# Will this change to a Trainium2 kernel pass its check?

The kernel runs 3 model parts in a row (aimv2, helium, llama1b) on the 8 cores of one Trainium2 chip. It is written with Tile and Bass and kept as a source tree under src/, which a build step joins into one file. The check builds it, runs it in the instruction-level simulator with the race detector on, and compares the outputs with a reference. The source before the change passes.

## The change

~~~diff
--- a/src/common/arena.py
+++ b/src/common/arena.py
@@ -20,12 +20,12 @@
     rows=(0, 1, 2, 3), q=4, k=5, v=6, table=7,
     scores=(0, 1, 2, 3), weights=(4, 7), mix=(5, 6), project=(7, 1, 2, 3),
     gate=(4, 4, 6, 4), up=(5, 5, 7, 5), hidden=(0, 1), down=((6, 7), (2, 3), (2, 3), (2, 3)),
-    fold=(2, 6, 2, 0), out=(2, 3, 0, 3),
+    fold=(2, 6, 2, 0), out=(2, 3, 3, 3),
 )
 HELIUM = SimpleNamespace(
     norm=(1, 0), raw=(6, 6, 4), swapped=(7, 7, 5), scores=((6, 7), (6, 7), (4, 5)), weights=(0, 1), project=(2, 6, 7),
 )
-LLAMA1B = SimpleNamespace(chain=3, qkv=2, past=2, values=2, keys=(2, 3, 4, 5))
+LLAMA1B = SimpleNamespace(chain=3, qkv=2, past=2, values=2, keys=(6, 7, 4, 5))
 class Arena:
     def __init__(self, nc, stack):
         self.nc = nc
--- a/src/helium/loads.py
+++ b/src/helium/loads.py
@@ -13,8 +13,7 @@
     k.stream.load("load_angles", loads)
 def load_front(k, b, after):
     low, high = rows(k, b, 0), rows(k, b, 1)
-    k.stream.load("load_helium", low[:1] + high, after=after)
-    k.stream.load("load_helium_kv", low[1:], queue="scalar", after=after)
+    k.stream.load("load_helium", [low[0], low[1], high[0], low[2], high[1], high[2]], after=after)
 def load_back(k, b, after):
     src = k.ins["helium_w_o"][:, :].rearrange("(k p) c -> p k c", p=P)
     k.stream.load("load_helium_o", pieces(b.wo, b.wo[:], src, 8), after=after)
--- a/src/schedule.py
+++ b/src/schedule.py
@@ -96,23 +96,21 @@
         (turn, a, 3), (rotate, b, 0), (own, a, b, 0), (warm, 4, 3),
         (scores, b, 0, 0), (scores, b, 0, 1), (fold, a, 2), (send_z, a, 2), (warm, 4, 3), (divide, b, 0, 0), (weights, b, 0, 0, dve), (warm, 4, 1),
         (divide, b, 0, 1), (weights, b, 0, 1, dve), (warm, 4, 1), *mix(0),
-        (down, a, 3, dve, act), (send_down, a, 3), (a_up.squares, a, 0, act), (up, a, 0, 0), (a_fold.rows, a, 1),
-        (sq, a, b, 1, dve), (products, a, b, 1, 0), (sums, b, 1), (roots, b, 1), (products, a, b, 1, 1), (rounded, b, 1), (values, b, 1),
-        (a_up.sums, a, 0), (a_up.roots, a, 0),
+        (down, a, 3, dve, act), (send_down, a, 3), (a_up.squares, a, 0, act), (up, a, 0, 0), keys[0], (a_up.sums, a, 0), (a_up.roots, a, 0),
+        (up, a, 0, 1), (a_up.activate, a, 0), keys[1], (a_fold.rows, a, 1), (turn, a, 0), (warm, 3, 1),
         (h_project.run, b, 0), (l_loads.load_front, c, [b.mixR[0]]), (l_loads.load_cache, c, "k", [1], [b.mixR[0]]),
-        (swap, b, 1), (l_enter.pick, b, c), (l_enter.send, c), (table, b, 1), (rotate, b, 1), (own, a, b, 1),
-        (scores, b, 1, 0), (scores, b, 1, 1), keys[0], (fold, a, 3), (send_z, a, 3), keys[1], (up, a, 0, 1), (a_fold.rows, a, 2),
-        (l_enter.gain, c), (l_loads.load_cache, c, "v", [0, 1], [c.xR]), (l_loads.load_back, c, [c.xR]),
-        (divide, b, 1, 0), (divide, b, 1, 1), (l_qkv.products, c, 0), (l_enter.sums, c), (l_enter.roots, c), (a_up.activate, a, 0),
-        (l_qkv.tables, c), (l_qkv.scale_tables, c), (l_qkv.products, c, 1),
-        (l_qkv.rotate, c), (weights, b, 1, 0, act), (weights, b, 1, 1, act), keys[2], keys[3],
-        (l_scores.spread, c), *mix(1), (turn, a, 0), (a_fold.rows, a, 3), (outputs.send_first, a, b), (l_scores.scores, c), (sq, a, b, 2, dve),
+        (sq, a, b, 1, dve), (l_enter.pick, b, c), (l_enter.send, c), (products, a, b, 1, 0), (sums, b, 1), (roots, b, 1), (products, a, b, 1, 1),
+        (rounded, b, 1), (values, b, 1), (fold, a, 3), (send_z, a, 3), (swap, b, 1), (table, b, 1), keys[2], (a_fold.rows, a, 2),
+        (l_enter.gain, c), (l_loads.load_cache, c, "v", [0, 1], [c.xR]), (l_loads.load_back, c, [c.xR]), (rotate, b, 1), (own, a, b, 1),
+        (l_qkv.products, c, 0), (l_enter.sums, c), (l_enter.roots, c), (l_qkv.tables, c), (l_qkv.scale_tables, c), (l_qkv.products, c, 1),
+        (l_qkv.rotate, c), keys[3], (scores, b, 1, 0), (scores, b, 1, 1),
+        (l_scores.spread, c), (a_fold.rows, a, 3), (outputs.send_first, a, b), (warm, 2, 2), (l_scores.scores, c), (sq, a, b, 2, dve),
         (l_scores.exponents, c), (products, a, b, 2, 0), (sums, b, 2), (roots, b, 2), (products, a, b, 2, 1), (l_scores.divide, c), (rounded, b, 2),
         (l_mix.turn, c), (table, b, 2), (swap, b, 2), (values, b, 2),
-        (l_mix.values, c), (rotate, b, 2), (own, a, b, 2), (warm, 6, 2), (l_mix.lift, c), (l_mix.send, c),
-        (scores, b, 2, 0), (scores, b, 2, 1), (down, a, 0, dve, act), (send_down, a, 0), (divide, b, 2, 0), (divide, b, 2, 1),
-        (weights, b, 2, 0, dve), (weights, b, 2, 1, act), *mix(2), (outputs.store_first, a, b), (l_project.run, b, c), (h_project.run, b, 1), (fold, a, 0),
-        (a_fold.rows, a, 0), (warm, 3, 2), (h_project.run, b, 2),
+        (l_mix.values, c), (rotate, b, 2), (own, a, b, 2), (divide, b, 1, 0), (divide, b, 1, 1), (warm, 6, 2), (l_mix.lift, c), (l_mix.send, c),
+        (scores, b, 2, 0), (scores, b, 2, 1), (weights, b, 1, 0, dve), (weights, b, 1, 1, act), *mix(1), (divide, b, 2, 0), (divide, b, 2, 1),
+        (down, a, 0, dve, act), (send_down, a, 0), (weights, b, 2, 0, dve), (weights, b, 2, 1, act), *mix(2), (outputs.store_first, a, b),
+        (l_project.run, b, c), (h_project.run, b, 1), (fold, a, 0), (a_fold.rows, a, 0), (warm, 3, 2), (h_project.run, b, 2),
         (outputs.send_last, a, b, c), (outputs.store_last, a, b, c),
     ]
 
~~~

## Review

The change moves PSUM bank numbers, regroups the Helium loads and reorders the schedule. Which banks does src/common/arena.py assign, and how does the Arena class place and release tiles?

~~~text
$ cat -n src/common/arena.py | sed -n '1,80p'
1	from types import SimpleNamespace
2	from src.common.types import BF16, F32, P
3	SLAB = 207 * 1024
4	BANKS = 8
5	K = 1024
6	ENTRY, ENTRY_KEYS, ENTRY_END = 0, 16 * K, 24 * K
7	WEIGHTS1, WEIGHTS1_END = 24 * K, 49 * K
8	WORK1, WORK1_END = 49 * K, 88 * K
9	SOFTMAX1 = WORK1
10	HEADS1 = WORK1 + 8 * K
11	HIDDEN1, HIDDEN1_END = WORK1 + 12 * K, WORK1 + 12 * K + 7040
12	DOWN1 = WORK1_END - 11 * K
13	WEIGHTS2, WEIGHTS2_END = 88 * K, 112 * K
14	TWIN2, TWIN2_END = WEIGHTS2 + 8 * K, WEIGHTS2 + 16 * K
15	WORK2, WORK2_END = 112 * K, 132 * K
16	CONSTS, CONSTS_END = 132 * K, 136 * K
17	RECEIVE, RECEIVE_END = 136 * K, 206 * K
18	assert RECEIVE_END <= SLAB
19	AIMV2 = SimpleNamespace(
20	    rows=(0, 1, 2, 3), q=4, k=5, v=6, table=7,
21	    scores=(0, 1, 2, 3), weights=(4, 7), mix=(5, 6), project=(7, 1, 2, 3),
22	    gate=(4, 4, 6, 4), up=(5, 5, 7, 5), hidden=(0, 1), down=((6, 7), (2, 3), (2, 3), (2, 3)),
23	    fold=(2, 6, 2, 0), out=(2, 3, 0, 3),
24	)
25	HELIUM = SimpleNamespace(
26	    norm=(1, 0), raw=(6, 6, 4), swapped=(7, 7, 5), scores=((6, 7), (6, 7), (4, 5)), weights=(0, 1), project=(2, 6, 7),
27	)
28	LLAMA1B = SimpleNamespace(chain=3, qkv=2, past=2, values=2, keys=(2, 3, 4, 5))
29	class Arena:
30	    def __init__(self, nc, stack):
31	        self.nc = nc
32	        self.slab = stack.enter_context(nc.sbuf_tensor("slab", [P, SLAB // 2], BF16))
33	        self.base = nc.sbuf_base - SLAB
34	        self.bank = [stack.enter_context(nc.psum_tensor(f"bank{i}", [P, 512], F32)) for i in range(BANKS)]
35	        self.used = {}
36	    def place(self, name, shape, dtype, at, end=SLAB):
37	        size = 2 if dtype == BF16 else 4
38	        for n in shape[1:]:
39	            size *= n
40	        assert at % 64 == 0 and at + size <= end, (name, at, size, end)
41	        tensor = self.nc.alloc_sbuf_tensor_at(name, list(shape), dtype, offset=self.base + at)
42	        self.used[name] = (at, at + size)
43	        return tensor, -(-(at + size) // 64) * 64
44	    def lay(self, places, at, end, prefix=""):
45	        out = {}
46	        for name, (shape, dtype) in places.items():
47	            out[name], at = self.place(prefix + name, shape, dtype, at, end)
48	        return out, at
49	def wide(bank):
50	    return bank.bitcast(BF16)
~~~

Banks are plain indices into eight PSUM tensors, and src/common/arena.py places SBUF by fixed offsets without any release, so lifetimes must come from elsewhere. What does src/schedule.py hold before the changed block, and which helper forms a_up?

~~~text
$ cat -n src/schedule.py | sed -n '1,80p'
1	from contextlib import ExitStack
2	from src import outputs
3	from src.aimv2 import attention as a_att
4	from src.aimv2 import fold as a_fold
5	from src.aimv2 import loads as a_loads
6	from src.aimv2 import mlp_down as a_down
7	from src.aimv2 import mlp_up as a_up
8	from src.aimv2 import norm as a_norm
9	from src.aimv2 import plan as a_plan
10	from src.aimv2 import project as a_project
11	from src.aimv2 import qkv as a_qkv
12	from src.common import arena, consts, exchange, gains
13	from src.common.core import Core
14	from src.common.play import CUT, play
15	from src.common.warm import warm
16	from src.helium import attention as h_att
17	from src.helium import loads as h_loads
18	from src.helium import norm as h_norm
19	from src.helium import plan as h_plan
20	from src.helium import project as h_project
21	from src.helium import qkv as h_qkv
22	from src.helium import weights as h_weights
23	from src.llama1b import cache as l_cache
24	from src.llama1b import enter as l_enter
25	from src.llama1b import loads as l_loads
26	from src.llama1b import mix as l_mix
27	from src.llama1b import plan as l_plan
28	from src.llama1b import project as l_project
29	from src.llama1b import qkv as l_qkv
30	from src.llama1b import scores as l_scores
31	def run(tc, ins, outs):
32	    with ExitStack() as stack:
33	        k = Core(tc, ins, outs, stack)
34	        a = a_plan.Plan(k.arena)
35	        b = h_plan.Plan(k.arena, a.receive_end)
36	        c = l_plan.Plan(k.arena, b.work_end, b.receive_end)
37	        k.gains = gains.Gains(k.arena, k.consts.end, arena.CONSTS_END)
38	        with exchange.opened(tc, a.received + b.received + c.received, 32) as k.exchange, tc.manual_schedule():
39	            play(k, "enter", enter(k, a, b, c))
40	            play(k, "aimv2", aimv2(k, a, b, c))
41	            play(k, "helium", helium(k, a, b, c))
42	def enter(k, a, b, c):
43	    dve = k.dve
44	    turn, copy, squares = a_norm.turn, a_norm.copy, a_norm.squares
45	    return [
46	        (a_loads.load_entry, a),
47	        (consts.first,), CUT,
48	        (a_loads.load_index,), (a_loads.load_mlp, a), (h_loads.load_angles, b),
49	        (warm, 7, 4), (turn, a, 0), (copy, a, 0, dve), (squares, a, 0), (warm, 7, 3), CUT,
50	        (gains.turn, 7, 1), CUT,
51	        (turn, a, 1), (copy, a, 1, dve), (squares, a, 1), (turn, a, 2), (copy, a, 2, dve), (squares, a, 2),
52	        (turn, a, 3), (copy, a, 3, dve), (squares, a, 3), (warm, 7, 1), (a_norm.roots, a), (l_loads.load_cache, c, "k", [0], []),
53	        (a_loads.load_own, a),
54	        (consts.rest,), (h_weights.constants, b), CUT,
55	    ]
56	def aimv2(k, a, b, c):
57	    act, dve = k.act, k.dve
58	    scores, exponents, weights, copy, mix, send_mix = a_att.scores, a_att.exponents, a_att.weights, a_att.copy, a_att.mix, a_att.send
59	    project, send_x1 = a_project.run, a_project.send
60	    gain = lambda lane, w, tiles: (a_up.gains, a, lane, w, tiles)
61	    scale = lambda lane, half, tiles: (h_weights.scale, b, lane, half, tiles)
62	    sq, up, sums, roots = a_up.squares, a_up.products, a_up.sums, a_up.roots
63	    activate, turn, down, send_down = a_up.activate, a_up.turn, a_down.run, a_down.send
64	    queries, keys, values = a_qkv.copy_queries, a_qkv.copy_keys, a_qkv.copy_values
65	    return [
66	        (a_qkv.gains_qk, a), (a_qkv.gains_v, a), (a_norm.diagonals, a), (a_qkv.products_qk, a),
67	        (a_qkv.products_v, a, range(6)), (queries, a, 1, 1), (keys, a), (queries, a, 2, 2),
68	        (scores, a, 1), (a_qkv.products_v, a, (6, 7)), (scores, a, 2), (scores, a, 3), (exponents, a, 1), (values, a),
69	        (queries, a, 0, 1), (scores, a, 0), (exponents, a, 2),
70	        (warm, 4, 2), (weights, a, 1), (exponents, a, 3), (warm, 5, 2), (copy, a, 1, dve), (mix, a, 1), (send_mix, a, 1),
71	        (weights, a, 2), (warm, 6, 1), (copy, a, 2, act), (exponents, a, 0), (mix, a, 2), (send_mix, a, 2),
72	        (weights, a, 3), (warm, 5, 2), (copy, a, 3, dve), (mix, a, 3), (send_mix, a, 3),
73	        (gains.turn, 4, 2), (weights, a, 0), (warm, 6, 1), (copy, a, 0, act), (warm, 4, 3),
74	        (project, a, 1), (send_x1, a, 1), gain(dve, a.wg, range(3)), (mix, a, 0),
75	        (project, a, 2), (send_x1, a, 2), (send_mix, a, 0), gain(dve, a.wg, range(3, 8)), gain(act, a.wu, range(2)),
76	        (project, a, 3), (send_x1, a, 3), gain(dve, a.wu, range(4, 8)), gain(act, a.wu, range(2, 4)), (warm, 4, 6),
77	        (sq, a, 1, dve), (h_loads.load_front, b, [a.x1R[1]]),
78	        (up, a, 1, 0), (sums, a, 1), (roots, a, 1), (up, a, 1, 1), (activate, a, 1),
79	        (up, a, 2, 0), (sq, a, 2, dve), (turn, a, 1), (h_weights.twice, b), (sums, a, 2), (roots, a, 2), (warm, 2, 1),
80	        (down, a, 1, dve, act), (send_down, a, 1),
~~~

src/schedule.py imports Core from src/common/core.py. How does it order accesses to the banks, and does it raise at build time?

~~~text
$ cat -n src/common/core.py | sed -n '1,80p'
1	from src.common.arena import Arena
2	from src.common.consts import Consts
3	from src.common.lanes import Lanes
4	from src.common.stream import Stream
5	class Core(Lanes):
6	    def __init__(self, tc, ins, outs, stack):
7	        super().__init__(tc)
8	        self.nc, self.ins, self.outs = tc.nc, ins, outs
9	        self.arena = Arena(tc.nc, stack)
10	        self.bank = self.arena.bank
11	        self.consts = Consts(self.arena, self.touched)
12	        self.stream = Stream(tc)
13	        self.exchange = None
14	        self.held, self.busy = {}, set()
15	    def take(self, lane, *names):
16	        self.wait_for(lane, *names)
17	        for name in names:
18	            if isinstance(name, int):
19	                assert name not in self.busy, f"bank {name} is still in use"
20	                self.busy.add(name)
21	    def wait_for(self, lane, *names):
22	        assert not self.busy & set(names), f"of banks {names} one is still in use"
23	        lane.wait(*(self.held.get(name) for name in names))
24	    def give(self, mark, *names):
25	        for name in names:
26	            self.held[name] = mark
27	            self.busy.discard(name)
28	        return mark
~~~

src/schedule.py imports play and CUT from src/common/play.py. How does play turn the ordered list of steps into sections?

~~~text
$ cat -n src/common/play.py | sed -n '1,70p'
1	CUT = "cut"
2	OUTSIDE = ("send", "store", "load")
3	def play(k, name, steps):
4	    inside, count = [], 0
5	    def flush():
6	        nonlocal count
7	        if inside:
8	            with k.section(f"{name}{count}"):
9	                for fn, *args in inside:
10	                    fn(k, *args)
11	            inside.clear()
12	            count += 1
13	    for step in steps:
14	        if step == CUT:
15	            flush()
16	        elif step[0].__name__.split("__")[-1].startswith(OUTSIDE):
17	            flush()
18	            step[0](k, *step[1:])
19	        else:
20	            inside.append(step)
21	    flush()
~~~

take asserts at build time that a bank is not busy, and play cuts sections at each send, store or load step. How do Lanes, section, wait and touched set and check marks across sections?

~~~text
$ cat -n src/common/lanes.py | sed -n '1,80p'
1	from contextlib import contextmanager
2	from dataclasses import dataclass
3	@dataclass(frozen=True)
4	class Mark:
5	    lane: "Lane"
6	    section: int
7	    n: int
8	def flat(marks):
9	    for m in marks:
10	        if isinstance(m, tuple):
11	            yield from flat(m)
12	        elif m is not None:
13	            yield m
14	class Lane:
15	    def __init__(self, tc, engine, name):
16	        self.engine, self.sem = engine, tc.alloc_semaphore(name)
17	        self.n, self.section, self.done = 0, 0, None
18	    def begin(self, section, done):
19	        self.n, self.section, self.done = 0, section, done
20	    def add(self, inst):
21	        inst.then_inc(self.sem, 1)
22	        self.n += 1
23	        return Mark(self, self.section, self.n)
24	    def wait(self, *marks):
25	        last = {}
26	        for m in flat(marks):
27	            if m.section == self.section and m.n > last.get(m.lane.sem.num, m).n - 1:
28	                last[m.lane.sem.num] = m
29	        for m in last.values():
30	            self.engine.wait_ge(m.lane.sem, m.n)
31	    def over(self, *tensors):
32	        self.done.setdefault((self.sem, self.n), []).extend(t[:] for t in tensors)
33	class Lanes:
34	    def __init__(self, tc):
35	        nc = tc.nc
36	        self.tc, self.sections = tc, 0
37	        self.touched = {}
38	        self.pe = Lane(tc, nc.tensor, "pe")
39	        self.act = Lane(tc, nc.scalar, "act")
40	        self.dve = Lane(tc, nc.vector, "dve")
41	        self.pool = Lane(tc, nc.gpsimd, "pool")
42	        self.all = (self.pe, self.act, self.dve, self.pool)
43	    @contextmanager
44	    def section(self, name):
45	        self.sections += 1
46	        self.touched.clear()
47	        done = {}
48	        for lane in self.all:
49	            lane.begin(self.sections, done)
50	        with self.tc.tile_critical(name=name, done=done):
51	            yield
52	            for lane in self.all:
53	                if lane.n:
54	                    lane.over(*self.touched.values())
~~~

The schedule moves the Helium attention steps, which src/schedule.py imports as h_att. How do scores, divide, weights, mix and send in src/helium/attention.py take and give slots and banks?

~~~text
$ cat -n src/helium/attention.py | sed -n '1,60p'
1	from src.common import attention
2	from src.common.arena import HELIUM
3	from src.common.types import P
4	from src.helium.config import HEADS
5	def slot(t, h):
6	    return (t * HEADS + h) % 3
7	def scores(k, b, t, h):
8	    nc, number, i, keys = k.nc, HELIUM.scores[t][h], t * HEADS + h, (t + 1) * P
9	    bank = k.bank[number]
10	    k.take(k.pe, number)
11	    k.pe.wait(b.at["rotated", t])
12	    nc.tensor.matmul(bank[:, 0:keys], b.qkT[:, h, t * P : keys], b.qkT[:, HEADS, 0:keys], start=True, stop=False)
13	    n = k.pe.add(nc.tensor.matmul(bank[:, t * P : keys], k.consts.ident[:], k.consts.causal[:], start=False, stop=True))
14	    k.pe.over(b.qkT)
15	    k.take(k.act, ("P", slot(t, h)))
16	    scale = (b.rq[t], b.at["scale", t], b.shift[i])
17	    b.at["powered", i] = attention.exponents(k, number, keys, b.nmax[i], b.P[slot(t, h)], b.rsum[i], n, scale)
18	    k.act.over(b.rq[t])
19	def divide(k, b, t, h):
20	    i = t * HEADS + h
21	    b.at["divided", i] = attention.divide(k, (t + 1) * P, b.P[slot(t, h)], b.rsum[i], b.rinv[i], b.at["powered", i])
22	def weights(k, b, t, h, lane):
23	    number, i, keys, s = HELIUM.weights[h], t * HEADS + h, (t + 1) * P, slot(t, h)
24	    n = attention.turn(k, number, keys, b.P[s], b.at.get(("divided", i)))
25	    k.give(n, ("P", s))
26	    k.take(lane, ("PT", s))
27	    b.at["copied", i] = attention.copy(k, number, keys, b.PT[s], n, lane)
28	def mix(k, b, t, h):
29	    number, i, s = HELIUM.scores[t][h], t * HEADS + h, slot(t, h)
30	    bank = k.bank[number]
31	    n = attention.mix(k, number, (t + 1) * P, b.v, b.PT[s], b.at["copied", i], b.at["scaled", t])
32	    k.give(n, ("PT", s))
33	    k.act.wait(n)
34	    k.give(k.act.add(k.nc.scalar.copy(b.mixs[t][:, h, :], bank[:, 0:P])), number)
35	    k.act.over(bank, b.mixs[t])
36	def send(k, b, t):
37	    k.exchange.gather(b.mixR[t][:], b.mixs[t][:], "R p h c -> S p R h c")
~~~

src/helium/attention.py line 6 gives three P slots, so (1,0) and (2,1) both get slot 2, and the new order runs scores of (2,1) ahead of weights of (1,0). The change also puts the up steps of tile 0, which use banks 4 and 5, ahead of other work. How do products, sums, roots, activate and turn in src/aimv2/mlp_up.py take and give banks?

~~~text
$ cat -n src/aimv2/mlp_up.py | sed -n '1,80p'
1	from src.aimv2.config import EPS, GAIN_M, HID, HIDDEN, KT, STAT, turn_of
2	from src.common import matmul, norms
3	from src.common.arena import AIMV2, wide
4	from src.common.types import ACT, ALU, P
5	GATE, UP, TURN = AIMV2.gate, AIMV2.up, AIMV2.hidden
6	def gains(k, p, lane, w, tiles):
7	    for i in tiles:
8	        g = k.consts.gains1[:, GAIN_M + i : GAIN_M + i + 1]
9	        if lane is k.act:
10	            n = lane.add(k.nc.scalar.activation(w[:, i, :], w[:, i, :], ACT.Copy, scale=g))
11	        else:
12	            n = lane.add(lane.engine.tensor_scalar(w[:, i, :], w[:, i, :], g, None, ALU.mult))
13	        p.at["gained", id(w), i] = n
14	    lane.over(w)
15	def squares(k, p, t, lane):
16	    p.at["squared", t] = norms.square(k, lane, p.sq[t][:], p.x1R[t][:])
17	    lane.over(p.x1R[t], p.sq[t])
18	def products(k, p, t, part):
19	    nc, i = k.nc, turn_of(t) % 2
20	    gate, up = k.bank[GATE[t]], k.bank[UP[t]]
21	    if part == 0:
22	        k.take(k.pe, GATE[t], UP[t])
23	    for j in range(part * KT // 2, (part + 1) * KT // 2):
24	        one = dict(start=j == 0, stop=j == KT - 1)
25	        k.pe.wait(p.at.get(("gained", id(p.wg), j)), p.at.get(("gained", id(p.wu), j)))
26	        nc.tensor.matmul(gate[:, 0:HIDDEN], p.x1R[t][:, j, :], p.wg[:, j, :], **one)
27	        inst = nc.tensor.matmul(up[:, 0:HIDDEN], p.x1R[t][:, j, :], p.wu[:, j, :], **one)
28	    p.at["multiplied", t] = k.pe.add(inst)
29	    k.pe.over(p.x1R[t], p.wg, p.wu, gate, up)
30	def sums(k, p, t):
31	    p.at["summed", t] = norms.sums(k, TURN[turn_of(t) % 2], p.sq[t], STAT, p.at["squared", t])
32	def roots(k, p, t):
33	    n = norms.root(k, TURN[turn_of(t) % 2], p.mean[t], p.rh[t], 4 * EPS, p.at["summed", t])
34	    p.at["rooted", t] = n
35	    k.dve.wait(n)
36	    p.at["halved", t] = k.dve.add(k.nc.vector.scalar_tensor_tensor(p.c[t][:], p.rh[t][:], 2.0, p.rh[t][:], ALU.mult, ALU.mult))
37	    k.dve.over(p.rh[t], p.c[t])
38	def activate(k, p, t):
39	    nc, i = k.nc, turn_of(t) % 2
40	    gate, up = k.bank[GATE[t]], k.bank[UP[t]]
41	    k.take(k.act, ("tanh", i))
42	    k.act.wait(p.at["multiplied", t], p.at["rooted", t])
43	    n = k.act.add(nc.scalar.activation(p.tanh[i][:], gate[:, 0:HIDDEN], ACT.Tanh, scale=p.rh[t][:]))
44	    k.act.over(p.rh[t])
45	    k.take(k.dve, ("gate", i), ("hid", i))
46	    k.dve.wait(n)
47	    n = k.dve.add(nc.vector.scalar_tensor_tensor(p.gate[i][:], p.tanh[i][:], 1.0, gate[:, 0:HIDDEN], ALU.add, ALU.mult))
48	    k.give(n, GATE[t], ("tanh", i))
49	    k.dve.over(gate, p.tanh[i])
50	    k.dve.wait(n, p.at["halved", t])
51	    n = k.dve.add(nc.vector.scalar_tensor_tensor(p.hid[i][:], up[:, 0:HIDDEN], p.c[t][:], p.gate[i][:], ALU.mult, ALU.mult))
52	    p.at["hidden", t] = k.give(n, UP[t], ("gate", i))
53	    k.dve.over(up, p.gate[i], p.c[t], p.hid[i])
54	def turn(k, p, t):
55	    nc, i = k.nc, turn_of(t) % 2
56	    bank = k.bank[TURN[i]]
57	    out = wide(bank)[:, 0 : 3 * P].rearrange("p (j c) -> p j c", j=3)
58	    k.take(k.pe, TURN[i])
59	    k.pe.wait(p.at["hidden", t])
60	    n = k.pe.add(matmul.turn_blocks(nc, out, p.hid[i], k.consts.ident, HID))
61	    k.give(n, ("hid", i))
62	    k.pe.over(p.hid[i])
63	    k.act.wait(n)
64	    k.act.add(nc.scalar.copy(p.hidT[t][:, 0:2, :], out[:, 0:2, :]))
65	    p.at["turned", t] = k.give(k.act.add(nc.scalar.copy(p.hidT[t][0:96, 2, :], out[0:96, 2, :])), TURN[i])
66	    k.act.over(bank, p.hidT[t])
~~~

sums and roots in src/aimv2/mlp_up.py call norms helper code not yet read. How does src/common/norms.py take and give banks in sums and root?

~~~text
$ cat -n src/common/norms.py | sed -n '1,60p'
1	from src.common import matmul
2	from src.common.types import ACT, ALU
3	def square_rows(nc, junk, ssq, x, width):
4	    return nc.scalar.activation(junk, x, ACT.Square, scale=width**-0.5, accum_out=ssq)
5	def square_rows_with_eps(nc, junk, mean, x, width, eps):
6	    return nc.vector.tensor_tensor_reduce(junk, x, x, 1.0 / width, eps, ALU.mult, ALU.add, mean)
7	def add_eps(engine, out, mean, eps):
8	    return engine.tensor_scalar(out, mean, eps, None, ALU.add)
9	def inverse_root(k, r, shifted):
10	    exponent = k.consts.exponent[0 : r.shape[0], 0 : r.shape[1]]
11	    return k.nc.gpsimd.tensor_tensor(r, shifted, exponent, ALU.pow)
12	def scale_rows(nc, engine, out, x, r):
13	    return engine.tensor_scalar(out, x, r, None, ALU.mult)
14	def square(k, lane, sq, x):
15	    if lane is k.act:
16	        return lane.add(k.nc.scalar.activation(sq, x, ACT.Square))
17	    return lane.add(k.nc.vector.tensor_tensor(sq, x, x, ALU.mult))
18	def sums(k, number, sq, stat, squared):
19	    bank, column, rows = k.bank[number], k.consts.stat[:, stat : stat + 1], sq.shape[2]
20	    k.take(k.pe, number)
21	    k.pe.wait(squared)
22	    n = k.pe.add(matmul.accumulate(k.nc, bank[0:rows, 0:1], [(sq[:, j, :], column) for j in range(sq.shape[1])]))
23	    k.pe.over(sq, bank)
24	    return n
25	def root(k, number, mean, r, eps, summed):
26	    bank, rows = k.bank[number], mean.shape[0]
27	    k.dve.wait(summed)
28	    n = k.give(k.dve.add(add_eps(k.nc.vector, mean[:], bank[0:rows, 0:1], eps)), number)
29	    k.dve.over(bank)
30	    k.pool.wait(n)
31	    n = k.pool.add(inverse_root(k, r[:], mean[:]))
32	    k.pool.over(mean, r)
33	    return n
~~~

The new order runs keys[0] earlier, ahead of the second half of up for tile 0, and src/schedule.py imports the Llama plan from src/llama1b/plan.py. Which offsets do the Llama tiles get, and whose bytes lie there?

~~~text
$ cat -n src/llama1b/plan.py | sed -n '1,80p'
1	from src.common import arena
2	from src.common.places import Places, per
3	from src.common.types import BF16, CORES, F32, P
4	from src.llama1b.config import HEAD, HEADS, KT, OUT, PAIRS, PAST, QUARTERS, ROWS, SEQS, TILES
5	CACHE = {
6	    **per(2, "kc", [P, SEQS // 2, TILES, HEAD], BF16),
7	    "vc": ([P, SEQS, TILES, HEAD], BF16),
8	    "keysT": ([P, PAIRS, PAST], BF16),
9	}
10	FRONT_A = {"wq": ([P, KT, HEADS * HEAD], BF16)}
11	FRONT_B = {"wkv": ([P, CORES, 2, 2, HEAD], BF16)}
12	BACK = {"wo": ([P, KT, OUT], BF16)}
13	EARLY = {
14	    "cosn": ([SEQS, 32], BF16),
15	    "sinn": ([SEQS, 32], BF16),
16	    "xs": ([P, 2, SEQS], BF16),
17	    "ownT": ([SEQS, QUARTERS, P], BF16),
18	    "mixq": ([P, QUARTERS, HEAD], BF16),
19	    "trigr": ([SEQS, 2, 2, 32], F32),
20	}
21	TURN_A = {"turnA": ([SEQS, HEADS + 1, HEAD], F32), "vnew": ([SEQS, HEAD], BF16)}
22	TURN_B = {"turnB": ([SEQS, HEADS + 1, HEAD], F32), "knew": ([P, SEQS], BF16)}
23	TURNED = {"turned": ([SEQS, HEADS + 1, HEAD], BF16)}
24	SPREAD = {
25	    "spread": ([P, PAIRS * (ROWS + 8)], BF16),
26	    "trig": ([SEQS, 2, 2, 32], F32),
27	}
28	TAIL = {
29	    "sq": ([P, KT, SEQS], BF16),
30	    "xg": ([P, KT, SEQS], BF16),
31	    "weights": ([ROWS, PAST + SEQS], BF16),
32	    "weightsT": ([P, TILES, ROWS], BF16),
33	    "mixs": ([P, 2, SEQS], BF16),
34	    "ys": ([SEQS, OUT], BF16),
35	    "mean": ([SEQS, 1], F32),
36	    "r": ([SEQS, 1], F32),
37	    "nmax": ([ROWS, 3], F32),
38	    "rsum": ([ROWS, 3], F32),
39	    "rinv": ([ROWS, 1], F32),
40	}
41	RECEIVE = {"xR": ([P, CORES, 2, SEQS], BF16), "mixR": ([P, CORES, 2, SEQS], BF16), "yN": ([SEQS, CORES, OUT], BF16)}
42	class Plan(Places):
43	    def __init__(self, arena_, work_at, receive_at):
44	        super().__init__(arena_, "l_")
45	        self.at = {}
46	        self.lay(CACHE, arena.ENTRY, arena.ENTRY_END)
47	        self.lay(FRONT_A, arena.TWIN2, arena.TWIN2_END)
48	        self.lay(SPREAD, self.lay(FRONT_B, arena.WEIGHTS1, arena.WEIGHTS1 + 4 * arena.K), arena.WEIGHTS1 + 6 * arena.K)
49	        self.lay(BACK, arena.RECEIVE, arena.RECEIVE + 8 * arena.K)
50	        self.lay(EARLY, work_at, arena.WORK2_END)
51	        rows = arena.HIDDEN1
52	        self.lay(TURN_A, rows, rows + 1408)
53	        self.lay(TURN_B, rows + 2 * 1408, rows + 3 * 1408)
54	        self.lay(TURNED, rows + 4 * 1408, rows + 4 * 1408 + 704)
55	        self.lay(TAIL, self.receive(RECEIVE, receive_at, arena.RECEIVE_END), arena.SLAB)
~~~

src/schedule.py also imports the AIMV2 plan. Where does src/aimv2/plan.py place wg, wu, hid, hidT and sq, which the reordered tile 0 steps use?

~~~text
$ cat -n src/aimv2/plan.py | sed -n '1,80p'
1	from src.aimv2.config import HIDDEN, KT, PARTS, STEP, TILES, TOKENS
2	from src.common import arena
3	from src.common.places import Places, per
4	from src.common.types import BF16, CORES, F32, P
5	ENTRY = {
6	    **per(TILES, "x", [P, KT * P], BF16),
7	    **per(2, "junk", [P, KT * P], BF16),
8	    "diag": ([P, 2, TILES, P], BF16),
9	    "table": ([P, TOKENS], F32),
10	}
11	TURNED = {"hT": ([P, KT, TOKENS], BF16)}
12	SQUARES = per(TILES, "sq", [P, KT, P], BF16)
13	WEIGHTS = {
14	    **per(PARTS, "w1", [P, 2, STEP, P], BF16),
15	    "w1v": ([P, KT, P], BF16),
16	    "wo": ([P, KT, P], BF16),
17	    "wg": ([P, KT, HIDDEN], BF16),
18	    "wu": ([P, KT, HIDDEN], BF16),
19	    "wd": ([P, 3, KT * P], BF16),
20	}
21	SOFTMAX = {**per(TILES, "P", [P, TOKENS], BF16), **per(TILES, "PT", [P, TILES, P], BF16)}
22	HEADS = {
23	    "qT": ([P, TOKENS], BF16),
24	    "kT": ([P, TOKENS], BF16),
25	    "v": ([P, TILES, P], BF16),
26	}
27	ROWS = {
28	    **per(2, "tanh", [P, HIDDEN], F32),
29	    **per(2, "gate", [P, HIDDEN], F32),
30	    **per(2, "hid", [P, HIDDEN], BF16),
31	}
32	WORK = {
33	    "xs": ([P, TILES, P], BF16),
34	    **per(TILES, "mixs", [P, P], BF16),
35	    **per(TILES, "x1f", [P, P], F32),
36	    **per(TILES, "x1s", [P, P], BF16),
37	    **per(TILES, "ys", [P, P], BF16),
38	    **per(TILES, "yn", [P, P], BF16),
39	    "ssq": ([P, TILES], F32),
40	    "r": ([P, TILES], F32),
41	    "high": ([P, TILES], BF16),
42	    "low": ([P, TILES], F32),
43	    **per(TILES, "nmax", [P, 1], F32),
44	    **per(TILES, "rsum", [P, 1], F32),
45	    **per(TILES, "rinv", [P, 1], F32),
46	    **per(TILES, "mean", [P, 1], F32),
47	    **per(TILES, "rh", [P, 1], F32),
48	    **per(TILES, "c", [P, 1], F32),
49	}
50	DOWN = {**per(TILES, "dns", [P, KT, P], BF16), **per(TILES, "hidT", [P, 3, P], BF16)}
51	RECEIVE = {
52	    **per(TILES, "mixR", [P, CORES, P], BF16),
53	    **per(TILES, "x1R", [P, CORES, P], BF16),
54	    **per(TILES, "dnR", [P, CORES, P], BF16),
55	    **per(TILES - 1, "zR", [P, CORES, P], BF16),
56	    **per(TILES, "yN", [P, CORES, P], BF16),
57	}
58	class Plan(Places):
59	    def __init__(self, arena_):
60	        super().__init__(arena_, "a_")
61	        self.at = {}
62	        self.lay(ENTRY, arena.ENTRY, arena.ENTRY_KEYS)
63	        self.lay(TURNED, arena.ENTRY_KEYS, arena.ENTRY_END)
64	        self.lay(SQUARES, arena.ENTRY_KEYS, arena.ENTRY_END)
65	        self.lay(WEIGHTS, arena.WEIGHTS1, arena.WEIGHTS1_END)
66	        self.lay(SOFTMAX, arena.SOFTMAX1, arena.HEADS1)
67	        self.lay(HEADS, arena.HEADS1, arena.HIDDEN1)
68	        self.lay(ROWS, arena.HIDDEN1, arena.HIDDEN1_END)
69	        self.lay(WORK, arena.HIDDEN1_END, arena.DOWN1)
70	        self.lay(DOWN, arena.DOWN1, arena.WORK1_END)
71	        self.receive_end = self.receive(RECEIVE, arena.RECEIVE, arena.RECEIVE_END)
~~~

src/llama1b/plan.py line 46 lays kc, vc and keysT from ENTRY, and src/aimv2/plan.py line 64 lays sq at ENTRY_KEYS, which may be the same bytes. Which pairs does each step of src/llama1b/cache.py write in keysT, on which lane?

~~~text
$ cat -n src/llama1b/cache.py | sed -n '1,45p'
1	from src.common.arena import LLAMA1B, wide
2	from src.common.types import P
3	from src.llama1b.config import HEAD, PAIRS, SEQS, TILES
4	BANKS = LLAMA1B.keys
5	def turn(k, c, first, number, lane, copy):
6	    nc, bank, half = k.nc, k.bank[number], c.kc[first // (PAIRS // 2)]
7	    k.take(k.pe, number)
8	    out = wide(bank)[:].rearrange("p (j t c) -> p j t c", j=2, t=TILES)
9	    for j in range(2):
10	        for t in range(TILES):
11	            for s in range(2):
12	                keys = half[:, (2 * (first + j) + s) % (SEQS // 2), t, :]
13	                inst = nc.tensor.transpose(out[s * HEAD : (s + 1) * HEAD, j, t, :], keys, k.consts.ident[:])
14	    n = k.pe.add(inst)
15	    k.pe.over(half)
16	    lane.wait(n)
17	    dst = c.keysT[:, first : first + 2, :].rearrange("p j (t c) -> p j t c", t=TILES)
18	    c.at["keys", first] = k.give(lane.add(copy(dst, out)), number)
19	    lane.over(bank, c.keysT)
20	def steps(k, c):
21	    act, dve = (k.act, k.nc.scalar.copy), (k.dve, k.nc.vector.tensor_copy)
22	    return [(turn, c, 2 * i, BANKS[i], *(act, dve)[i % 2]) for i in range(4)]
~~~

The sizes of kc, vc and keysT depend on SEQS, TILES, HEAD, PAIRS and PAST. What values do the config files give these names?

~~~text
$ grep -rnE '^(SEQS|TILES|HEAD|PAIRS|PAST|KT|P|HEADS|HIDDEN|CORES|P, |ORDER|def turn_of)|    return \(t|turn_of\(t\):|class Places|def lay|def receive|QUARTERS =|P = |CORES =' src
src/aimv2/config.py:2:TILES = TOKENS // 128
src/aimv2/config.py:3:ORDER = (1, 2, 3, 0)
src/aimv2/config.py:4:KT = WIDTH // 128
src/aimv2/config.py:5:PARTS, STEP = 2, 4
src/aimv2/config.py:11:def turn_of(t):
src/aimv2/plan.py:22:HEADS = {
src/common/arena.py:10:HEADS1 = WORK1 + 8 * K
src/common/arena.py:11:HIDDEN1, HIDDEN1_END = WORK1 + 12 * K, WORK1 + 12 * K + 7040
src/common/arena.py:44:    def lay(self, places, at, end, prefix=""):
src/common/gains.py:8:PARTS, STEP, PAIRS = 2, 4, 8
src/common/consts.py:5:PLACES = {
src/common/places.py:3:class Places:
src/common/places.py:6:    def lay(self, places, at, end):
src/common/places.py:14:    def receive(self, places, at, end):
src/common/types.py:8:P = 128
src/common/types.py:9:CORES = 8
src/llama1b/config.py:1:SEQS, WIDTH, HEAD, HEADS, PAST = 16, 2048, 64, 4, 512
src/llama1b/config.py:2:KT = 16
src/llama1b/config.py:3:TILES = PAST // 128
src/llama1b/config.py:4:PAIRS = SEQS // 2
src/llama1b/config.py:5:QUARTERS = 4
src/helium/config.py:2:TILES = TOKENS // 128
src/helium/config.py:3:KT = 8
src/helium/attention.py:6:    return (t * HEADS + h) % 3
~~~

The last lines showed keys[0] copying to keysT pairs 0 and 1 on act, and the sizes. kc is 2 x 8*4*64*2 = 8192, vc 16*4*64*2 = 8192, so keysT starts at 16384, equal to ENTRY_KEYS, where AIMV2 sq starts. Does the simulator report the unordered read of sq tile 0, the P slot, or something else?

## Verdict

1. The change moves keys[0] ahead of a_up.sums for tile 0, and scores of (2,0) and (2,1) ahead of weights of (1,0).
2. keysT pairs 0 and 1 take 2*512*2 = 2048 bytes from 16384; AIMV2 sq tile 0 takes 8*128*2 = 2048 bytes from 16384 (llama1b/plan.py 46, aimv2/plan.py 64). Before, sums preceded keys[0] in an earlier section. Now both lie in one section: PE sums waits for the act square (norms.py 20-21), and the act copy waits for the PE key transposes, which stand before sums (cache.py 14-18). Nothing orders the act write with the PE read. This likely fires first.
3. P slot 2 serves (1,0) and (2,1) (helium/attention.py 6). Line 15 waits for an earlier give of the slot in the same section (core.py 23, lanes.py 27); the give of (1,0) comes later, so exponents on act overwrite P[2] with no order against the turn of (1,0). Before, weights of (1,0) came first. This likely fires too.
4. Banks: keys[2] and keys[3] use 4 and 5 after activate gives them.
5. Open: the lowering of load_front's queue merge was not read; the gather order, banks of unread files and outputs.py were not closed. They weigh less, likely harmless.
6. Outcome: data race, likely reported at the sq tile 0 bytes.

Forecast: data race.

## The check

~~~text
tile_stack_aimv2_helium_llama1b.py: 45 modules, 1637 lines
E   concourse.bass_interp.WorkerRaceCondition: Worker process crashed during simulation: 1 (exit code 1), 2 (exit code 1), 3 (exit code 1), 4 (exit code 1), 5 (exit code 1), 6 (exit code 1), 7 (exit code 1), 8 (exit code 1)
E   Worker 1 raised bass_rust.RaceCondition: Single-core race (core 0)
E   WRITE(timed_kernel/l_keysT_297) without proper synchronization with prior op READ(timed_kernel/a_sq0_116) which is PE instruction #450, but this WRITE is only synchronized with PE instructions through #449.
E   Prior Instruction I-1508 :  PE Matmult wait:S[dve]>=118 out=[dt.float32@bank1_set:[[512, 128], [1, 1]]] in=[dt.bfloat16@timed_kernel/stat_101_set:[[4, 128], [1, 1]], dt.bfloat16@timed_kernel/a_sq0_116_set:[[1024, 128], [1, 128]]] start_tensor_calc=True stop_tensor_calc=False tile_size=(128, 128) tile_position=(0, 0)  layer=timed_kernel
E   Current Instruction I-1506 : ACT TensorCopy wait:S[pe]>=89 out=[dt.bfloat16@timed_kernel/l_keysT_297_set:[[4096, 128], [1, 1024]]] in=[dt.bfloat16@bank6_set:[[1024, 128], [1, 1024]]]  update:S[act]++1 layer=timed_kernel
E   Prior READ AP: PhysicalAccessPattern(ap=[[1024, 128], [1, 128]], offset=0, dtype=dt.bfloat16, dynamic_ap_info=None, memref='timed_kernel/a_sq0_116', memsetref='timed_kernel/a_sq0_116_set', shape_register=None, bass_ap=None)
E   Current WRITE AP: PhysicalAccessPattern(ap=[[4096, 128], [1, 1024]], offset=0, dtype=dt.bfloat16, dynamic_ap_info=None, memref='timed_kernel/l_keysT_297', memsetref='timed_kernel/l_keysT_297_set', shape_register=None, bass_ap=None)
E   Shadow view of prior READ:213
E   Shadow view of current WRITE:743
E   Prior Instruction Traceback:
E     File "test_sim_stack_aimv2_helium_llama1b.py", line 1161, in test_tile_stack_aimv2_helium_llama1b
E       _rtest()
E     File "test_sim_stack_aimv2_helium_llama1b.py", line 867, in test_tile_stack_aimv2_helium_llama1b
E       _ret = tile_stack_aimv2_helium_llama1b_kernel(tc, ins, outs)
E     File "src/main.py:14, in tile_stack_aimv2_helium_llama1b_kernel
E       schedule__run(tc, ins, outs)
E     File "src/schedule.py:41, in schedule__run
E       common_play__play(k, "helium", schedule__helium(k, a, b, c))
E     File "src/common/play.py:17, in common_play__play
E       flush()
E     File "src/common/play.py:10, in flush
E       fn(k, *args)
E     File "src/aimv2/mlp_up.py:31, in aimv2_mlp_up__sums
E       p.at["summed", t] = common_norms__sums(k, aimv2_mlp_up__TURN[aimv2_config__turn_of(t) % 2], p.sq[t], aimv2_config__STAT, p.at["squared", t])
E     File "src/common/norms.py:22, in common_norms__sums
E       n = k.pe.add(common_matmul__accumulate(k.nc, bank[0:rows, 0:1], [(sq[:, j, :], column) for j in range(sq.shape[1])]))
E     File "src/common/matmul.py:6, in common_matmul__accumulate
E       inst = nc.tensor.matmul(out, lhsT, rhs, start=start and i == 0, stop=stop and i == len(pairs) - 1)
E   Current Instruction Traceback:
E     File "test_sim_stack_aimv2_helium_llama1b.py", line 1161, in test_tile_stack_aimv2_helium_llama1b
E       _rtest()
E     File "test_sim_stack_aimv2_helium_llama1b.py", line 867, in test_tile_stack_aimv2_helium_llama1b
E       _ret = tile_stack_aimv2_helium_llama1b_kernel(tc, ins, outs)
E     File "src/main.py:14, in tile_stack_aimv2_helium_llama1b_kernel
E       schedule__run(tc, ins, outs)
E     File "src/schedule.py:41, in schedule__run
E       common_play__play(k, "helium", schedule__helium(k, a, b, c))
E     File "src/common/play.py:17, in common_play__play
E       flush()
E     File "src/common/play.py:10, in flush
...
E     File "src/llama1b/cache.py:18, in llama1b_cache__turn
E       c.at["keys", first] = k.give(lane.add(copy(dst, out)), number)
E   caused by RuntimeError: in instruction I-1506: OpDebugInfo(OpDebugInfoData { op_name: None, tensorizer_id: None, filename: Some("tile_stack_aimv2_helium_llama1b.py"), lineno: Some(1208), bass_funcname: Some("llama1b_cache__turn"), kernel_name: Some("test_tile_stack_aimv2_helium_llama1b:timed_kernel"), 
E   (The other workers' errors are in this exception's `raised`, and on stderr.)
1 failed
~~~

## Finding the cause

The check reports the race forecast in point 2 of the verdict: the act copy to keysT is not ordered after the PE read of sq tile 0. Are the lines with keys[0], a_up.sums and the scores and weights of tile 1 and 2 in src/schedule.py the ones of the change, each once?

~~~text
$ grep -rnE 'keys\[|a_up\.sums|weights, b, 1|scores, b, 2|divide, b, 1' src/schedule.py
62:    sq, up, sums, roots = a_up.squares, a_up.products, a_up.sums, a_up.roots
99:        (down, a, 3, dve, act), (send_down, a, 3), (a_up.squares, a, 0, act), (up, a, 0, 0), keys[0], (a_up.sums, a, 0), (a_up.roots, a, 0),
100:        (up, a, 0, 1), (a_up.activate, a, 0), keys[1], (a_fold.rows, a, 1), (turn, a, 0), (warm, 3, 1),
103:        (rounded, b, 1), (values, b, 1), (fold, a, 3), (send_z, a, 3), (swap, b, 1), (table, b, 1), keys[2], (a_fold.rows, a, 2),
106:        (l_qkv.rotate, c), keys[3], (scores, b, 1, 0), (scores, b, 1, 1),
110:        (l_mix.values, c), (rotate, b, 2), (own, a, b, 2), (divide, b, 1, 0), (divide, b, 1, 1), (warm, 6, 2), (l_mix.lift, c), (l_mix.send, c),
111:        (scores, b, 2, 0), (scores, b, 2, 1), (weights, b, 1, 0, dve), (weights, b, 1, 1, act), *mix(1), (divide, b, 2, 0), (divide, b, 2, 1),
~~~

The race in the output is on keysT and sq tile 0, while src/outputs.py was left open in the verdict. Which tiles do send_first and store_first of src/outputs.py read, and do they need the mix of Helium tile 1?

~~~text
$ cat -n src/outputs.py | sed -n '1,60p'
1	from src.common.types import P
2	def rows(a, t):
3	    return a.yN[t], lambda r: a.yN[t][:, r, :], a.yn[t][:]
4	def block(b, t):
5	    return b.yN[t], lambda r: b.yN[t][:, r, :], b.ys[t][:]
6	def y0(k, a, t):
7	    return k.outs[0][t * P : (t + 1) * P, :].rearrange("p (r c) -> p r c", c=P), a.yN[t][:]
8	def y1(k, b, t):
9	    return k.outs[1][t * P : (t + 1) * P, :], b.yN[t][:]
10	def send_first(k, a, b):
11	    k.exchange.collect([rows(a, 1), rows(a, 2), rows(a, 3), block(b, 0)])
12	def store_first(k, a, b):
13	    k.exchange.store([y0(k, a, 1), y0(k, a, 2), y0(k, a, 3), y1(k, b, 0)])
14	def send_last(k, a, b, c):
15	    k.exchange.gather(c.yN[:], c.ys[:], "R b c -> S b R c")
16	    k.exchange.collect([rows(a, 0), block(b, 1), block(b, 2)])
17	    k.exchange.close()
18	def store_last(k, a, b, c):
19	    sp = k.nc.sync
20	    early = a.mixR + a.x1R + a.dnR + a.zR + a.yN[1:] + b.mixR + b.yN[:1] + [c.xR, c.mixR, *c.kc, c.vc, c.wo, c.wq, c.wkv, b.wo]
21	    sp.keepalive_nop([sp.lower_ap(t[:]) for t in early])
22	    k.exchange.store([y0(k, a, 0), y1(k, b, 1), (k.outs[2][:, :], c.yN[:]), y1(k, b, 2)])
~~~

The Llama qkv steps keep their order in the change but now stand beside other work. Which banks and slot names do the steps of src/llama1b/qkv.py take and give?

~~~text
$ cat -n src/llama1b/qkv.py | sed -n '1,80p'
1	from src.common import matmul
2	from src.common.arena import LLAMA1B
3	from src.common.types import ACT, ALU
4	from src.llama1b.config import COLUMNS, HEAD, HEADS, KT, SEQS
5	BANK = LLAMA1B.qkv
6	N = HEADS + 1
7	def tables(k, c):
8	    g, pool = k.nc.gpsimd, k.pool
9	    for i, sign in enumerate((-1.0, 1.0)):
10	        pool.add(g.tensor_copy(c.trig[:, 0, i, :], c.cosn[:]))
11	        n = pool.add(g.tensor_scalar(c.trig[:, 1, i, :], c.sinn[:], sign, None, ALU.mult))
12	    c.at["trig"] = n
13	    pool.add(g.memset(c.ownT[:], 0.0))
14	    k.give(pool.add(g.memset(c.spread[:], 0.0)), "llama tables")
15	    pool.over(c.cosn, c.sinn, c.trig, c.spread, c.ownT)
16	def scale_tables(k, c):
17	    k.act.wait(c.at["rooted"], c.at["trig"])
18	    c.at["trigr"] = k.act.add(k.nc.scalar.activation(c.trigr[:], c.trig[:], ACT.Copy, scale=c.r[:]))
19	    k.act.over(c.r, c.trig, c.trigr)
20	def products(k, c, part):
21	    nc, bank, q = k.nc, k.bank[BANK][0:SEQS, :], HEADS * HEAD
22	    if part == 0:
23	        k.take(k.pe, BANK)
24	        k.pe.wait(c.at["gained"])
25	    for i in range(part * KT // 2, (part + 1) * KT // 2):
26	        nc.tensor.matmul(bank[:, 0:q], c.xg[:, i, :], c.wq[:, i, :], start=i == 0, stop=False)
27	        inst = nc.tensor.matmul(bank[:, q:COLUMNS], c.xg[:, i, :], c.wkv[:, i // 2, :, i % 2, :], start=False, stop=i == KT - 1)
28	    c.at["multiplied"] = k.pe.add(inst)
29	    k.pe.over(c.xg, c.wq, c.wkv, k.bank[BANK])
30	def rotate(k, c):
31	    nc, dve, bank = k.nc, k.dve, k.bank[BANK][0:SEQS, :]
32	    heads = bank[:, 0 : N * HEAD].rearrange("b (h s e) -> b h s e", h=N, s=2)
33	    cos = c.trigr[:, 0, :, :].unsqueeze(1).to_broadcast([SEQS, N, 2, 32])
34	    turnA, turnB = (x[:].rearrange("b h (s e) -> b h s e", s=2) for x in (c.turnA, c.turnB))
35	    dve.wait(c.at["multiplied"], c.at["trigr"])
36	    dve.add(nc.vector.tensor_tensor(turnA, heads, cos, ALU.mult))
37	    for s in range(2):
38	        sin = c.trigr[:, 1, s, :].unsqueeze(1).to_broadcast([SEQS, N, 32])
39	        n = dve.add(nc.vector.tensor_tensor(turnB[:, :, s, :], heads[:, :, 1 - s, :], sin, ALU.mult))
40	    dve.wait(n)
41	    c.at["rotated"] = dve.add(nc.vector.tensor_tensor(c.turned[:], c.turnA[:], c.turnB[:], ALU.add))
42	    n = dve.add(nc.vector.tensor_scalar(c.vnew[:], bank[:, N * HEAD : COLUMNS], c.r[:], None, ALU.mult))
43	    c.at["vnew"] = k.give(n, BANK)
44	    dve.over(k.bank[BANK], c.r, c.trigr, c.vnew, c.turnA, c.turnB, c.turned)
~~~

The output leaves the Helium projection unseen. Which received tiles and banks do run and own_columns of src/helium/project.py use?

~~~text
$ cat -n src/helium/project.py | sed -n '1,40p'
1	from src.common import matmul
2	from src.common.arena import HELIUM
3	from src.common.types import P, ds
4	from src.helium.config import HEADS, OUT, OUT_KT
5	def own_columns(k, a, b, t):
6	    b.at["owned", t] = k.pool.add(k.nc.gpsimd.tensor_copy(b.zown[t][:], a.zR[t][:, ds(k.own_slot, 2), :]))
7	    k.pool.over(b.zown[t], a.zR[t])
8	def run(k, b, t):
9	    nc, number = k.nc, HELIUM.project[t]
10	    out = k.bank[number][:, 0:OUT]
11	    k.take(k.pe, number)
12	    k.pe.wait(b.at["owned", t])
13	    matmul.accumulate(nc, out, [(b.mixR[t][:, i // HEADS, i % HEADS, :], b.wo[:, i, :]) for i in range(OUT_KT)], stop=False)
14	    for j in range(2):
15	        inst = nc.tensor.matmul(out[:, j * P : (j + 1) * P], b.zown[t][:, j, :], k.consts.ident[:], start=False, stop=j == 1)
16	    n = k.pe.add(inst)
17	    k.pe.over(b.mixR[t], b.wo, b.zown[t])
18	    k.act.wait(n)
19	    b.at["projected", t] = k.give(k.act.add(nc.scalar.copy(b.ys[t][:], out)), number)
20	    k.act.over(k.bank[number], b.ys[t])
~~~

Those lines show that send_first collects rows of AIMV2 tiles 1 to 3 and block 0 of Helium, so it needs no mix of Helium tile 1, and that the Llama qkv steps take bank qkv alone. Does the kernel pass once sums of tile 0 precede keys[0] and the weights of Helium tile 1 precede the scores of tile 2?

The message names the act write of keysT (src/llama1b/cache.py line 18) against the PE read of sq tile 0 (src/common/norms.py line 22). Both tiles start at byte 16384 and overlap over 2048 bytes. The change put keys[0] ahead of a_up.sums at src/schedule.py line 99, in one section. The copy waits for PE count 89, the key transposes, and the sums matmuls come after them on PE, so nothing orders them. With sums first, the count awaited by the copy also covers the read. The patch should also cure the second hazard of the verdict: line 111 lets exponents of (2,1) overwrite P slot 2 before weights of (1,0) transposes it, and with weights first, the take of P slot 2 waits for that transpose.

~~~diff
--- a/src/schedule.py
+++ b/src/schedule.py
@@ -96,7 +96,7 @@
         (turn, a, 3), (rotate, b, 0), (own, a, b, 0), (warm, 4, 3),
         (scores, b, 0, 0), (scores, b, 0, 1), (fold, a, 2), (send_z, a, 2), (warm, 4, 3), (divide, b, 0, 0), (weights, b, 0, 0, dve), (warm, 4, 1),
         (divide, b, 0, 1), (weights, b, 0, 1, dve), (warm, 4, 1), *mix(0),
-        (down, a, 3, dve, act), (send_down, a, 3), (a_up.squares, a, 0, act), (up, a, 0, 0), keys[0], (a_up.sums, a, 0), (a_up.roots, a, 0),
+        (down, a, 3, dve, act), (send_down, a, 3), (a_up.squares, a, 0, act), (up, a, 0, 0), (a_up.sums, a, 0), keys[0], (a_up.roots, a, 0),
         (up, a, 0, 1), (a_up.activate, a, 0), keys[1], (a_fold.rows, a, 1), (turn, a, 0), (warm, 3, 1),
         (h_project.run, b, 0), (l_loads.load_front, c, [b.mixR[0]]), (l_loads.load_cache, c, "k", [1], [b.mixR[0]]),
         (sq, a, b, 1, dve), (l_enter.pick, b, c), (l_enter.send, c), (products, a, b, 1, 0), (sums, b, 1), (roots, b, 1), (products, a, b, 1, 1),
@@ -108,7 +108,7 @@
         (l_scores.exponents, c), (products, a, b, 2, 0), (sums, b, 2), (roots, b, 2), (products, a, b, 2, 1), (l_scores.divide, c), (rounded, b, 2),
         (l_mix.turn, c), (table, b, 2), (swap, b, 2), (values, b, 2),
         (l_mix.values, c), (rotate, b, 2), (own, a, b, 2), (divide, b, 1, 0), (divide, b, 1, 1), (warm, 6, 2), (l_mix.lift, c), (l_mix.send, c),
-        (scores, b, 2, 0), (scores, b, 2, 1), (weights, b, 1, 0, dve), (weights, b, 1, 1, act), *mix(1), (divide, b, 2, 0), (divide, b, 2, 1),
+        (weights, b, 1, 0, dve), (weights, b, 1, 1, act), (scores, b, 2, 0), (scores, b, 2, 1), *mix(1), (divide, b, 2, 0), (divide, b, 2, 1),
         (down, a, 0, dve, act), (send_down, a, 0), (weights, b, 2, 0, dve), (weights, b, 2, 1, act), *mix(2), (outputs.store_first, a, b),
         (l_project.run, b, c), (h_project.run, b, 1), (fold, a, 0), (a_fold.rows, a, 0), (warm, 3, 2), (h_project.run, b, 2),
         (outputs.send_last, a, b, c), (outputs.store_last, a, b, c),
~~~

The race on keysT and sq tile 0 should go, since the act copy then waits for a PE count past sums, and no race on P slot 2 should follow. The kernel likely passes; a race from the merged Helium loads or the new gather order is the remaining risk.

~~~text
tile_stack_aimv2_helium_llama1b.py: 45 modules, 1637 lines
Relative error of output 0 in the simulator: 3.684e-03
Relative error of output 1 in the simulator: 6.046e-03
Relative error of output 2 in the simulator: 7.651e-03
1 passed
~~~

The fix was run again with one part left out at a time (lines of the changed kernel):
- src/schedule.py:99: needed; without it: E   concourse.bass_interp.WorkerRaceCondition: Worker process crashed during simulation: 2 (exit code 1), 3 (exit code 1), 4 (exit code 1), 5 (exit code 1), 6 (exit code 1), 7 (exit code 1), 8 (exit c
- src/schedule.py:111: needed; without it: E   concourse.bass_interp.WorkerRaceCondition: Worker process crashed during simulation: 2 (exit code 1), 3 (exit code 1), 4 (exit code 1), 5 (exit code 1), 6 (exit code 1), 7 (exit code 1)

## Why

The change fails because src/schedule.py line 99 put keys[0] ahead of a_up.sums for tile 0. l_keysT and a_sq0 share bytes; the act copy into l_keysT waits for the pe semaphore at 89, which covers PE instructions through #449, while the read of a_sq0 is #450, and the detector raised RaceCondition on that pair. Line 111 is a second hazard: scores of (2,1) precede weights of (1,0), and both use Helium P slot 2. The patch that reordered both lines passed, and leaving out either part brought back a WorkerRaceCondition; the printed text of those two runs names no tile, so P slot 2 rests on the source lines. For these two reuses, the check passed with the old tile's PE read queued before the PE work that the new write waited for, and reversing either failed.

Read before the verdict: src/common/arena.py:1-80, src/schedule.py:1-80, src/common/core.py:1-80, src/common/play.py:1-70, src/common/lanes.py:1-80, src/helium/attention.py:1-60, src/aimv2/mlp_up.py:1-80, src/common/norms.py:1-60, src/llama1b/plan.py:1-80, src/aimv2/plan.py:1-80, src/llama1b/cache.py:1-45.
